# Will this change to a Trainium2 kernel pass its check?

The kernel runs 3 model parts in a row (tinystar, lstm, stablelm) on the 8 cores of one Trainium2 chip. It is written with Tile and Bass and kept as a source tree under src/, which a build step joins into one file. The check builds it, runs it in the instruction-level simulator with the race detector on, and compares the outputs with a reference. The source before the change passes.

## The change

~~~diff
--- a/src/duet.py
+++ b/src/duet.py
@@ -11,8 +11,12 @@
         self.own, self.vectors, self.ins = lanes.dma(), vectors, ins
     def turn(self, n):
         return lambda s: self.keys.turn(s, n)
-    def pump(self, n):
-        return lambda s: self.stream.pump(s, n)
+    def pump(self, n, behind=False):
+        def piece(s):
+            if behind:
+                s.sp.wait(s.dve, s.dve.n)
+            self.stream.pump(s, n)
+        return piece
     def drive(self, i, quarters, step=(0, 1)):
         return lambda s: cell.drive(s, self.arena, self.c, self.ls, i, quarters, step)
     def second_drive(self, s):
@@ -26,12 +30,16 @@
         return piece
     def own_inputs(self, s):
         project.own_columns(s, self.c, self.ls, s.dve)
-    def product(self, i):
-        return lambda s: project.product(s, self.arena, self.c, self.ls, i, 7)
-    def turned_rows(self, i):
-        return lambda s: project.turned(s, self.arena, self.c, self.ls, i, 7)
-    def first_rows(self, s):
-        project.first_rows(s, self.arena, self.c, self.ls, 6)
+    def own_rows(self, *steps):
+        def piece(s):
+            for n in steps:
+                project.rows(s, self.arena, self.c, self.ls, n, 7, s.act)
+        return piece
+    def first_rows(self, n):
+        def piece(s):
+            project.rows(s, self.arena, self.c, self.ls, n, 7, s.dve)
+            project.first_rows(s, self.arena, self.ls, n, 6)
+        return piece
     def statistics(self, s):
         heads.statistics(s, self.sl)
     def own_columns(self, s):
@@ -64,14 +72,14 @@
         low, high = (0, 1), (2, 3)
         return (
             (self.second_drive, self.pump(3), self.drive(1, low), self.turn(6)),
-            (self.drive(1, high), self.own_inputs, self.columns, self.pump(2), self.drive(2, low), self.turn(2), self.decode.prepare),
-            (self.product(0), self.drive(2, (2,)), self.first_rows, self.pump(2), self.drive(2, (3,)), self.turned_rows(0), self.turn(4)),
+            (self.drive(1, high), self.own_inputs, self.columns, self.pump(2), self.first_rows(0), self.drive(2, low), self.turn(2), self.decode.prepare),
+            (self.first_rows(1), self.pump(2, behind=True), self.drive(2, high), self.turn(4)),
             (self.statistics, self.drive(3, low + high)),
             (self.own_columns, self.pump(2), self.qkv(0), self.qkv(1), self.rotate),
-            (self.pump(4), self.queries, self.product(1), self.scores(0), self.turned_rows(1), self.rows(0)),
-            (self.pump(4), self.product(2), self.scores(1), self.scores(2), self.rows(1), self.weigh(0), self.weigh(1), self.rows(2), self.spread(0), self.spread(1)),
+            (self.pump(4), self.queries, self.own_rows(2, 3), self.scores(0), self.rows(0)),
+            (self.pump(4), self.own_rows(4, 5), self.scores(1), self.scores(2), self.rows(1), self.weigh(0), self.weigh(1), self.rows(2), self.spread(0), self.spread(1)),
             (self.scores(3), self.rows(3), self.weigh(2), self.weigh(3), self.qkv(2), self.mixed(0), self.mixed(1), self.spread(2),
-             self.taken(0), self.finished(0), self.spread(3), self.mixed(2), self.mixed(3)),
+             self.taken(0), self.finished(0), self.spread(3), self.own_rows(6), self.mixed(2), self.mixed(3)),
         )
     def sends(self):
         ls, sl, out = self.ls, self.sl, self.outputs
@@ -97,13 +105,10 @@
         with Section(lanes, "mix") as s:
             self.taken(1)(s)
             self.finished(1)(s)
-            self.turned_rows(2)(s)
-            self.product(3)(s)
+            self.own_rows(7)(s)
         for half in range(2):
             self.exchange.gather(sl.mixall[half][:].rearrange("p r u b -> p r (u b)"), sl.mixt[half][:].rearrange("p u b -> p (u b)"))
         output.run(lanes, arena, sl, 0)
-        with Section(lanes, "rows") as s:
-            self.turned_rows(3)(s)
         output.run(lanes, arena, sl, 1)
         rows = [outputs.rows(ls, i) for i in (2, 3)]
         last = [(sl.y2all[half][part], sl.y2[half][part], lambda r, half=half, part=part: sl.y2all[half][part, r, :], range(8))
--- a/src/lstm/load.py
+++ b/src/lstm/load.py
@@ -9,11 +9,12 @@
     return view[:, bass.ds(pid, 1)]
 def loads(ins, c, p):
     bias = ins["lstm_b_in"].rearrange("(o g c u) -> o g c u", o=1, g=4, c=8)
-    b_in = Load(p.b_in, *((p.b_in[0:1, q * P:(q + 1) * P], bias[:, q, bass.ds(c.pid, 1), :].rearrange("o c u -> o (c u)")) for q in range(4)))
+    b_row = own(c.pid, ins["lstm_b_o"].rearrange("(o c n) -> o c n", o=1, c=8)).rearrange("o c n -> o (c n)")
+    b_in = Load(p.b_in, *((p.b_in[0:1, q * P:(q + 1) * P], bias[:, q, bass.ds(c.pid, 1), :].rearrange("o c u -> o (c u)")) for q in range(4)),
+                (p.b_in[0:1, 4 * P:], b_row))
     c0 = own(c.pid, ins["lstm_c0"].rearrange("b (c u) -> b c u", c=8)).rearrange("b c u -> b (c u)")
-    b_row = own(c.pid, ins["lstm_b_o"].rearrange("(o c n) -> o c n", o=1, c=8)).rearrange("o c n -> o (c n)")
     w_own = own(c.pid, ins["lstm_w_o"].rearrange("(k p) (c u) -> p c k u", p=P, c=8)).rearrange("p c k u -> p (c k) u")
     h0 = [Load(t, (t[:], ins["lstm_h0"][:, i * HID // 2:(i + 1) * HID // 2])) for i, t in enumerate(p.h0)]
     return [gate_columns(c.pid, p.w_back, ins["lstm_w_back"]), gate_columns(c.pid, p.w_in, ins["lstm_w_in"]), *h0, Load(p.c0, (p.c0[:], c0)),
-            Load(p.b_row, (p.b_row[:], b_row)), b_in, Load(p.w_own, (p.w_own[:], w_own))]
+            b_in, Load(p.w_own, (p.w_own[:], w_own))]
 
--- a/src/lstm/plan.py
+++ b/src/lstm/plan.py
@@ -18,13 +18,12 @@
         self.gate = act.take("ls_gate", [P, 4, SEQS], F32)
         self.prod = act.take("ls_prod", [P, 2, SEQS], F32)
         self.xsend = act.take("ls_xsend", [P, STEPS, FT, PER], BF16)
-        self.yt = act.take("ls_yt", [P, 2, SEQS], BF16)
         self.y1 = [act.take(f"ls_y1{i}", [SEQS, 2, P], BF16) for i in range(4)]
         self.y0 = arena.region("act", skip=46080).take("y0", [P, FT * P], BF16)
         const = arena.region("const", skip=11 * 1024)
         self.w_own = const.take("ls_w_own", [P, KT, P], BF16)
-        self.b_in = const.take("ls_b_in", [P, 4 * P], BF16)
-        self.b_own = const.take("ls_b_own", [P, 1], F32)
+        self.b_in = const.take("ls_b_in", [P, 5 * P], BF16)
+        self.natural = const.take("ls_natural", [SEQS, SEQS], BF16)
         raw = arena.region("raw")
         self.w_in = raw.take("ls_w_in", [P, KT, 4 * P], BF16)
         self.w_back = raw.take("ls_w_back", [P, KT, 4 * P], BF16)
@@ -32,6 +31,5 @@
         self.h0 = [keys.take(f"ls_h0{i}", [SEQS, HID // 2], BF16) for i in range(2)]
         late = arena.region("ring", skip=62 * 1024)
         self.c0 = late.take("ls_c0", [SEQS, P], BF16)
-        self.b_row = late.take("ls_b_row", [1, P], BF16)
         self.first = late.take("ls_first", [P, P], BF16)
 
--- a/src/lstm/project.py
+++ b/src/lstm/project.py
@@ -1,44 +1,38 @@
 import concourse.bass as bass
 from src.common import moves
-from src.common.types import P, Act
+from src.common.types import P
 from src.lstm.config import AHEAD, FT, KT, PER, SEQS
+FIRST = (slice(0, SEQS), slice(SEQS, P))
 def own_columns(s, c, p, lane):
+    copy = s.lanes.nc.scalar.copy if lane is s.act else s.lanes.nc.vector.tensor_copy
     for i, n in enumerate(AHEAD):
         src = p.xt[i][:].rearrange("p r (n f b) -> p n f r b", f=FT, b=PER)[:, :, bass.ds(c.pid % FT, 1)]
         out = p.xown[:, i:i + n, :].rearrange("p n (f r b) -> p n f r b", f=1, r=8)
-        lane.mark((s.lanes.nc.scalar.copy if lane is s.act else s.lanes.nc.vector.tensor_copy)(out, src))
-    s.done(lane, p.xown, *p.xt)
-def product(s, arena, c, p, i, bank):
-    nc = s.lanes.nc
-    ps = arena.bank(bank)[:, 0:2 * SEQS]
+        lane.mark(copy(out, src))
+    lane.mark(copy(p.natural[:].rearrange("p (b r) -> p r b", r=8), c.ident[0:SEQS, 0:SEQS].rearrange("p (r b) -> p r b", r=8)))
+    s.done(lane, p.xown, p.natural, c.ident, *p.xt)
+def rows(s, arena, c, p, n, bank, lane):
+    nc, i, t = s.lanes.nc, *divmod(n, 2)
+    ps = arena.bank(bank)[0:SEQS, 0:P]
     s.claim(s.pe, bank)
     for k in range(KT):
-        nc.tensor.matmul(ps, lhsT=p.w_own[:, k, :], rhs=p.state[i][:, :, k, :], start=k == 0, stop=False)
-    last = nc.tensor.matmul(ps, lhsT=c.ident[:], rhs=p.xown[:, 2 * i:2 * i + 2, :], start=False, stop=True)
-    s.act.wait(s.pe, s.pe.mark(last))
-    s.claim(s.act, "yt read")
-    for t in range(2):
-        out, src = p.yt[:, t, :].rearrange("p (b r) -> p r b", r=8), ps[:, t * SEQS:(t + 1) * SEQS].rearrange("p (r b) -> p r b", r=8)
-        last = nc.scalar.activation(out, src, Act.Identity, bias=p.b_own[:, 0:1])
-    n = s.act.mark(last)
-    s.give(bank, s.act)
-    s.give("yt", s.act, n)
-    s.done(s.pe, p.w_own, p.state[i], p.xown, c.ident, arena.pairs[bank // 2])
-    s.done(s.act, p.yt, p.b_own, arena.pairs[bank // 2])
-def turned(s, arena, c, p, i, bank):
-    ps = arena.bank16(bank)[0:SEQS, 0:2 * P]
-    s.claim(s.pe, bank, "yt")
-    n = moves.turn(s, c, ps, [p.yt[:, t, :] for t in range(2)])
-    s.give("yt read", s.pe, n)
-    s.give(bank, s.act, moves.copy_after(s, s.act, p.y1[i][:].rearrange("p t u -> p (t u)"), ps, (s.pe, n)))
-    s.done(s.pe, p.yt, c.ident, arena.pairs[bank // 2])
-    s.hand(s.act, p.y1[i])
-    s.done(s.act, arena.pairs[bank // 2])
-def first_rows(s, arena, c, p, bank):
-    ps = arena.bank16(bank)[:, 0:P]
-    s.claim(s.pe, bank, "yt")
-    n = moves.turn(s, c, ps, [p.yt[:].rearrange("p t b -> p (t b)")[:, 0:P]])
-    s.give(bank, s.dve, moves.copy_after(s, s.dve, p.first[:], ps, (s.pe, n)))
-    s.done(s.pe, p.yt)
+        nc.tensor.matmul(ps, lhsT=p.state[i][:, t, k, :], rhs=p.w_own[:, k, :], start=k == 0, stop=False)
+    nc.tensor.matmul(ps, lhsT=p.xown[:, n, :], rhs=c.ident[:], start=False, stop=False)
+    k = s.pe.mark(nc.tensor.matmul(ps, lhsT=c.ones[:, 0:SEQS], rhs=p.b_in[:, 4 * P:], start=False, stop=True))
+    s.done(s.pe, p.w_own, p.state[i], p.xown, p.b_in, c.ident, c.ones, arena.pairs[bank // 2])
+    k = moves.copy_after(s, lane, p.y1[i][:, t, :], ps, (s.pe, k))
+    s.give(bank, lane, k)
+    s.give(("rows", n), lane, k)
+    s.hand(lane, p.y1[i])
+    s.done(lane, arena.pairs[bank // 2])
+def first_rows(s, arena, p, n, bank):
+    nc, part = s.lanes.nc, FIRST[n]
+    ps = arena.bank(bank)[part, 0:P]
+    s.claim(s.pe, bank, ("rows", n))
+    n = s.pe.mark(nc.tensor.matmul(ps, lhsT=p.natural[:, 0:part.stop - part.start], rhs=p.y1[0][:, n, :], start=True, stop=True))
+    s.give(bank, s.dve, moves.copy_after(s, s.dve, p.first[part, :], ps, (s.pe, n)))
+    s.hand(s.pe, p.y1[0])
+    s.done(s.pe, p.natural, arena.pairs[bank // 2])
     s.hand(s.dve, p.first)
+    s.done(s.dve, arena.pairs[bank // 2])
 
--- a/src/lstm/start.py
+++ b/src/lstm/start.py
@@ -29,12 +29,10 @@
     moves.copy_after(s, s.dve, by_core(p.h0t[:]), natural(ps[:, 0:KT * SEQS]), (s.pe, n))
     s.hand(s.dve, p.h0t)
     ps = arena.bank16(5)
-    nc.tensor.transpose(ps[:, 0:SEQS], p.c0[:], c.ident[0:SEQS, 0:SEQS])
-    n = s.pe.mark(nc.tensor.transpose(ps[:, SEQS:SEQS + 1], p.b_row[:], c.ident[0:1, 0:1]))
+    n = s.pe.mark(nc.tensor.transpose(ps[:, 0:SEQS], p.c0[:], c.ident[0:SEQS, 0:SEQS]))
     moves.copy_after(s, s.act, by_core(p.cell[0][:].unsqueeze(1)), natural(ps[:, 0:SEQS]), (s.pe, n))
-    moves.copy(s, s.act, p.b_own[:], ps[:, SEQS:SEQS + 1])
     cell.fold(s, p)
-    s.done(s.pe, *p.h0, p.c0, p.b_row, c.ident, arena.pairs[2])
+    s.done(s.pe, *p.h0, p.c0, c.ident, arena.pairs[2])
     s.done(s.dve, arena.pairs[2])
-    s.done(s.act, p.cell[0], p.b_own, arena.pairs[2])
+    s.done(s.act, p.cell[0], arena.pairs[2])
 
--- a/src/outputs.py
+++ b/src/outputs.py
@@ -5,21 +5,21 @@
     def __init__(self, nc, outs, pid):
         self.nc, self.outs, self.pid = nc, outs, pid
         self.y0 = nc.dram_tensor("y0all", [P, 8, D], BF16)
-        self.y1 = [nc.dram_tensor(f"y1all{i}", [SEQS, 8, 2 * P], BF16) for i in range(STEPS // 2)]
+        self.y1 = [nc.dram_tensor(f"y1all{i}", [SEQS, 2, 8 * P], BF16) for i in range(STEPS // 2)]
     def buffers(self):
         return [self.y0[:, :, :], *(t[:, :, :] for t in self.y1)]
     def tokens(self, ls, *cores):
         return self.y0[:, cores[0]:cores[-1] + 1, :], ls.y0[:], lambda r: self.y0[:, r, :], cores
     def rows(self, ls, i):
-        return self.y1[i][:, :, :], ls.y1[i][:].rearrange("b t u -> b (t u)"), lambda r: self.y1[i][:, r, :], range(8)
+        return self.y1[i][:, :, :], ls.y1[i][:], lambda r: self.y1[i][:, :, r * P:(r + 1) * P], range(8)
     def store_tokens(self):
         self.nc.sync.dma_start(out=self.outs[0].rearrange("(i c) d -> i c d", c=8), in_=self.y0[:, :, :], max_dma_last_dim=512,
                                cond=self.pid < 1)
     def store_rows(self, i):
-        for k in range(2):
-            first = (2 * i + k) * SEQS
-            rows = self.outs[1][first:first + SEQS, :].rearrange("b (r u) -> b r u", u=P)
-            self.nc.sync.dma_start(out=rows, in_=self.y1[i][:, :, k * P:(k + 1) * P], cond=self.pid < 1)
+        for t in range(2):
+            first = (2 * i + t) * SEQS
+            rows = self.outs[1][first:first + SEQS, :].rearrange("(b r) n -> r b n", r=8)
+            self.nc.sync.dma_start(out=rows, in_=self.y1[i][:, t, :].rearrange("(r b) n -> r b n", r=8), cond=self.pid < 1)
     def store_last(self, y2, half):
         rows = slice(half * 64, half * 64 + 64)
         self.nc.sync.dma_start(out=self.outs[2][rows, :], in_=y2[rows].rearrange("b r n -> b (r n)"), cond=self.pid < 1)
--- a/src/schedule.py
+++ b/src/schedule.py
@@ -28,11 +28,11 @@
     for i, slot in ((0, 5), (2, 2), (4, 3), (6, 4)):
         for load in values[i:i + 2]:
             load.over(slots[slot])
-    w_back, w_in, h0a, h0b, c0, b_row, b_in, w_own = lstm_load.loads(ins, c, ls)
+    w_back, w_in, h0a, h0b, c0, b_in, w_own = lstm_load.loads(ins, c, ls)
     for slot, loads in ((0, w_q), (1, w_k), (6, (c0, *w_v))):
         for load in loads:
             load.over(slots[slot])
-    return [*first, *second[:3], w_back, w_in, h0a, h0b, b_in, w_own, *second[3:], c0, b_row, *values[:2], *keys[:12], *w_q, *keys[12:15], *w_v, *w_k,
+    return [*first, *second[:3], w_back, w_in, h0a, h0b, b_in, w_own, *second[3:], c0, *values[:2], *keys[:12], *w_q, *keys[12:15], *w_v, *w_k,
             keys[15], *values[2:12], *w_o, *values[12:]]
 def run(tc, ins, outs):
     nc = tc.nc
--- a/src/tinystar/layers.py
+++ b/src/tinystar/layers.py
@@ -3,7 +3,7 @@
 def run(lanes, arena, c, p, stream, exchange, ins, vectors, y, tail, keys):
     gap = start.run(lanes, arena, c, p, stream, ins, *vectors)
     for l in range(LAYERS):
-        project.run(lanes, arena, c, p, l, stream, ((5, 0), (2, 4))[l])
+        project.run(lanes, arena, c, p, l, stream, ((5, 0), (2, 3))[l])
         exchange.gather(p.kvall[l][:], p.kv[:])
         if l == 0:
             start.later(lanes, arena, c, p, gap)
~~~

## Review

The diff rewrites the duet pieces, adds project.rows, whose copy runs on a lane given to it, and adds a wait and give/claim keys. This look opens src/duet.py to learn in which order the pieces run.

~~~text
$ cat -n src/duet.py | sed -n '1,80p'
1	from src.common import norm
2	from src.common.order import Section
3	from src.common.types import Act
4	from src.common.warm import warm
5	from src.lstm import cell, project, start, steps
6	from src.stablelm import attend, heads, load, output
7	class Duet:
8	    def __init__(self, lanes, arena, c, ls, sl, keys, stream, exchange, ins, vectors):
9	        self.lanes, self.arena, self.c, self.ls, self.sl, self.stream, self.exchange = lanes, arena, c, ls, sl, stream, exchange
10	        self.keys, self.decode = keys, attend.Decode(lanes.nc, arena, c, sl)
11	        self.own, self.vectors, self.ins = lanes.dma(), vectors, ins
12	    def turn(self, n):
13	        return lambda s: self.keys.turn(s, n)
14	    def pump(self, n):
15	        return lambda s: self.stream.pump(s, n)
16	    def drive(self, i, quarters, step=(0, 1)):
17	        return lambda s: cell.drive(s, self.arena, self.c, self.ls, i, quarters, step)
18	    def second_drive(self, s):
19	        self.drive(0, range(4), (1,))(s)
20	    def columns(self, s):
21	        load.columns(s, self.arena, self.c, self.sl, 4)
22	    def warm(self, n):
23	        def piece(s):
24	            warm(s, self.arena, 5, self.c.ident[:], self.ls.w_back[:, 0, :], n)
25	            s.done(s.pe, self.c.ident)
26	        return piece
27	    def own_inputs(self, s):
28	        project.own_columns(s, self.c, self.ls, s.dve)
29	    def product(self, i):
30	        return lambda s: project.product(s, self.arena, self.c, self.ls, i, 7)
31	    def turned_rows(self, i):
32	        return lambda s: project.turned(s, self.arena, self.c, self.ls, i, 7)
33	    def first_rows(self, s):
34	        project.first_rows(s, self.arena, self.c, self.ls, 6)
35	    def statistics(self, s):
36	        heads.statistics(s, self.sl)
37	    def own_columns(self, s):
38	        load.own_input(s, self.c, self.sl, self.own)
39	    def qkv(self, part):
40	        return lambda s: heads.project(s, self.arena, self.c, self.sl, part)
41	    def rotate(self, s):
42	        heads.rotate(s, self.sl)
43	    def queries(self, s):
44	        heads.spread(s, self.arena, self.c, self.sl, self.decode)
45	    def scores(self, g):
46	        return lambda s: self.decode.scores(s, g)
47	    def rows(self, *groups):
48	        return lambda s: self.decode.rows(s, *groups)
49	    def weigh(self, g):
50	        return lambda s: self.decode.weigh(s, g)
51	    def spread(self, g):
52	        return lambda s: self.decode.spread(s, g)
53	    def mixed(self, g):
54	        return lambda s: self.decode.mix(s, g)
55	    def taken(self, half):
56	        def piece(s):
57	            self.decode.take(s, 2 * half)
58	            self.decode.take(s, 2 * half + 1)
59	            self.decode.new_weights(s, half)
60	        return piece
61	    def finished(self, half):
62	        return lambda s: self.decode.finish(s, half)
63	    def pieces(self):
64	        low, high = (0, 1), (2, 3)
65	        return (
66	            (self.second_drive, self.pump(3), self.drive(1, low), self.turn(6)),
67	            (self.drive(1, high), self.own_inputs, self.columns, self.pump(2), self.drive(2, low), self.turn(2), self.decode.prepare),
68	            (self.product(0), self.drive(2, (2,)), self.first_rows, self.pump(2), self.drive(2, (3,)), self.turned_rows(0), self.turn(4)),
69	            (self.statistics, self.drive(3, low + high)),
70	            (self.own_columns, self.pump(2), self.qkv(0), self.qkv(1), self.rotate),
71	            (self.pump(4), self.queries, self.product(1), self.scores(0), self.turned_rows(1), self.rows(0)),
72	            (self.pump(4), self.product(2), self.scores(1), self.scores(2), self.rows(1), self.weigh(0), self.weigh(1), self.rows(2), self.spread(0), self.spread(1)),
73	            (self.scores(3), self.rows(3), self.weigh(2), self.weigh(3), self.qkv(2), self.mixed(0), self.mixed(1), self.spread(2),
74	             self.taken(0), self.finished(0), self.spread(3), self.mixed(2), self.mixed(3)),
75	        )
76	    def sends(self):
77	        ls, sl, out = self.ls, self.sl, self.outputs
78	        first = lambda cores, *rows: [lambda: self.exchange.to_first(*(out.rows(ls, i) for i in rows), kept=[out.tokens(ls, *cores)])]
79	        steps = [first((0, 1)), first((2, 3)), [lambda: self.exchange.gather(sl.x[:], ls.first[:])], first((4,)), first((5,), 0), first((6,)),
80	                 first((7,), 1) + [lambda: out.store_rows(0)]]
~~~

The lines gave the piece order per step and showed sends: y1 pair 0 leaves in the fifth group and pair 1 in the seventh. This look reads the rest of src/duet.py: how do pieces, sends and lstm steps interleave?

~~~text
$ cat -n src/duet.py | sed -n '76,130p'
76	    def sends(self):
77	        ls, sl, out = self.ls, self.sl, self.outputs
78	        first = lambda cores, *rows: [lambda: self.exchange.to_first(*(out.rows(ls, i) for i in rows), kept=[out.tokens(ls, *cores)])]
79	        steps = [first((0, 1)), first((2, 3)), [lambda: self.exchange.gather(sl.x[:], ls.first[:])], first((4,)), first((5,), 0), first((6,)),
80	                 first((7,), 1) + [lambda: out.store_rows(0)]]
81	        return steps + [[out.store_tokens, lambda: out.store_rows(1)]]
82	    def run(self, outputs):
83	        self.outputs = outputs
84	        lanes, arena, c, ls, sl = self.lanes, self.arena, self.c, self.ls, self.sl
85	        start.send_inputs(ls, self.exchange)
86	        with Section(lanes, "start_state") as s:
87	            start.start_state(s, arena, c, ls)
88	            c.table(s, Act.Exp)
89	            load.small(s, self.ins, sl, self.vectors)
90	            self.keys.turn(s, 6)
91	        for n, (pieces, sends) in enumerate(zip(self.pieces(), self.sends())):
92	            steps.run(lanes, arena, c, ls, n, self.exchange, pieces, sends)
93	            if n == 3:
94	                norm.power(lanes, c, sl, self.exchange.cc.last_trigger)
95	                with Section(lanes, "centre") as s:
96	                    heads.turned(s, arena, c, sl)
97	        with Section(lanes, "mix") as s:
98	            self.taken(1)(s)
99	            self.finished(1)(s)
100	            self.turned_rows(2)(s)
101	            self.product(3)(s)
102	        for half in range(2):
103	            self.exchange.gather(sl.mixall[half][:].rearrange("p r u b -> p r (u b)"), sl.mixt[half][:].rearrange("p u b -> p (u b)"))
104	        output.run(lanes, arena, sl, 0)
105	        with Section(lanes, "rows") as s:
106	            self.turned_rows(3)(s)
107	        output.run(lanes, arena, sl, 1)
108	        rows = [outputs.rows(ls, i) for i in (2, 3)]
109	        last = [(sl.y2all[half][part], sl.y2[half][part], lambda r, half=half, part=part: sl.y2all[half][part, r, :], range(8))
110	                for half, part in enumerate((slice(0, 64), slice(64, 128)))]
111	        self.exchange.to_first(rows[0], last[0], rows[1], last[1], settle=ls.y0[:])
112	        for i in (2, 3):
113	            outputs.store_rows(i)
114	        for half in range(2):
115	            outputs.store_last(sl.y2all[half], half)
~~~

src/duet.py line 2 imports Section from src.common.order, and the changed code leans on its claim, give, hand and done. This look asks where those are defined and what state they keep.

~~~text
$ grep -rnE '.*' src/common/order.py
1:class Lane:
2:    def __init__(self, engine, sem):
3:        self.engine, self.sem, self.n, self.seen = engine, sem, 0, {}
4:    def mark(self, inst, by=1):
5:        inst.then_inc(self.sem, by)
6:        self.n += by
7:        return self.n
8:    def wait(self, other, n):
9:        if n > self.seen.get(other, 0):
10:            self.engine.wait_ge(other.sem, n)
11:            self.seen[other] = n
12:    def wait_self(self):
13:        self.wait(self, self.n)
14:class Lanes:
15:    def __init__(self, tc, dmas):
16:        nc = tc.nc
17:        self.tc, self.nc = tc, nc
18:        self.spare = [tc.alloc_semaphore(f"dma{i}") for i in range(dmas)]
19:        self.pe = Lane(nc.tensor, tc.alloc_semaphore("lane_pe"))
20:        self.act = Lane(nc.scalar, tc.alloc_semaphore("lane_act"))
21:        self.dve = Lane(nc.vector, tc.alloc_semaphore("lane_dve"))
22:        self.pool = Lane(nc.gpsimd, tc.alloc_semaphore("lane_pool"))
23:        self.sp = Lane(nc.sync, None)
24:        self.dmas = []
25:    def dma(self):
26:        lane = Lane(None, self.spare.pop(0))
27:        self.dmas.append(lane)
28:        return lane
29:class Section:
30:    def __init__(self, lanes, name):
31:        self.lanes, self.name, self.keys, self.credits, self.arrivals = lanes, name, {}, {}, {}
32:        self.ends, self.hands, self.banks = {}, [], {}
33:        self.pe, self.act, self.dve, self.pool, self.sp = lanes.pe, lanes.act, lanes.dve, lanes.pool, lanes.sp
34:    def _all(self):
35:        return [self.pe, self.act, self.dve, self.pool, self.sp, *self.lanes.dmas]
36:    def __enter__(self):
37:        for lane in self._all():
38:            lane.n, lane.seen = 0, {}
39:        self.guard = self.lanes.tc.tile_critical(name=self.name, done=self.keys)
40:        self.guard.__enter__()
(76 lines in all)
~~~

Lane.wait skips a wait whose count was already seen, and __enter__ (lines 36-40) resets every lane's count per Section. This look reads the end of src/common/order.py: what do claim, give, hand, done and __exit__ do, and where are the semaphores cleared?

~~~text
$ cat -n src/common/order.py | sed -n '36,76p'
36	    def __enter__(self):
37	        for lane in self._all():
38	            lane.n, lane.seen = 0, {}
39	        self.guard = self.lanes.tc.tile_critical(name=self.name, done=self.keys)
40	        self.guard.__enter__()
41	        return self
42	    def done(self, lane, *tensors):
43	        self.banks.update({(lane, t.name): (lane.n, t) for t in tensors if t.name.startswith("banks")})
44	        self.ends.setdefault(lane, {}).update((t.name, t) for t in tensors if not t.name.startswith("banks"))
45	    def hand(self, lane, *tensors, skip=0):
46	        self.hands.append((lane, lane.n + skip, tensors))
47	    def alone(self, c, lane, *tensors):
48	        self.hand(lane, *tensors)
49	        lane.mark(lane.engine.copy(c.spark[:], c.minus_half[:]) if lane is self.act else lane.engine.engine_nop())
50	    def early(self, lane, *tensors):
51	        lane.engine.clobber_nop([lane.engine.lower_ap(t[:]) for t in tensors])
52	    def give(self, what, lane, n=None):
53	        self.credits.setdefault(what, []).append((lane, lane.n if n is None else n))
54	    def claim(self, lane, *what):
55	        for one in what:
56	            for other, n in self.credits.pop(one, ()):
57	                lane.wait(other, n)
58	    def arrived(self, lane, tensor):
59	        for dma, n in self.arrivals.get(tensor.name, ()):
60	            lane.wait(dma, n)
61	    def load(self, lane, out, in_, *tensors, engine=None, run=None):
62	        cap = {"max_dma_last_dim": run} if run else {}
63	        n = lane.mark((engine or self.lanes.nc.sync).dma_start(out=out, in_=in_, **cap), 16)
64	        if tensors:
65	            self.done(lane, *tensors)
66	        return n
67	    def __exit__(self, *args):
68	        if args[0] is None:
69	            for (lane, _), (n, bank) in self.banks.items():
70	                self.keys.setdefault((lane.sem, n), []).append(bank[:])
71	            for lane, n, tensors in self.hands:
72	                self.keys.setdefault((lane.sem, min(n, lane.n)), []).extend(t[:] for t in tensors)
73	            for lane in self._all():
74	                if lane.n:
75	                    self.keys.setdefault((lane.sem, lane.n), []).extend(t[:] for t in self.ends.get(lane, {}).values())
76	        return self.guard.__exit__(*args)
~~~

Lines 42-76 showed that hand records the lane's count for its tiles, claim pops credits inside one Section, and nothing there clears a semaphore, which leaves that question to tile_critical. src/duet.py line 92 calls steps.run with the pieces; does each step open its own Section, and when do sends start?

~~~text
$ cat -n src/lstm/steps.py | sed -n '1,40p'
1	from src.common.order import Section
2	from src.common.warm import warm
3	from src.lstm import cell
4	def run(lanes, arena, c, p, n, exchange, pieces, after):
5	    i, t = divmod(n, 2)
6	    with Section(lanes, f"step{n}") as s:
7	        s.early(s.pe, arena.pairs[i % 2])
8	        s.early(s.act, p.gate, p.prod, arena.pairs[i % 2])
9	        s.early(s.dve, p.gate, p.prod, *p.cell, p.send[t])
10	        if n == 0:
11	            for q in cell.ORDER:
12	                cell.back(s, arena, p, 0, 0, q, p.h0t)
13	            warm(s, arena, 4, c.ident[:], p.w_back[:, 0, :], 8)
14	            s.done(s.pe, c.ident)
15	            def add(q):
16	                cell.drive(s, arena, c, p, 0, (q,), (0,))
17	                return s.pe.n
18	            state = p.h0t
19	        else:
20	            state = p.state[(n - 1) // 2]
21	            add = lambda q: s.pe.mark(cell.back(s, arena, p, i, t, q, state[:, (n - 1) % 2]))
22	        cell.advance(s, arena, p, i, t, add)
23	        s.give(p.w_back.name, s.pe)
24	        s.done(s.pe, p.w_back, arena.pairs[i % 2])
25	        s.hand(s.pe, state)
26	        s.sp.wait(s.dve, s.dve.n)
27	        for piece in pieces:
28	            piece(s)
29	    exchange.gather(p.state[i][:, t], p.send[t][:])
30	    for piece in after:
31	        piece()
~~~

Each step opens its own Section; sends follow it, so state n is gathered after step n and rows(n) of the diff comes later. Hazards opened: rhs p.b_in[:, 4 * P:] with c.ones, of which partition 0 alone is loaded by the diff; const and act offsets after b_in, natural and yt; PSUM banks 6 and 7; partition starts at SEQS. Which lines place and read these?

~~~text
$ grep -rnE 'b_in\b|\bones\b|^(SEQS|P|KT|FT|PER|STEPS|HID|AHEAD)\b|region\("(const|act)"|ls_y1|\.y1\b|\.first\b|SEQS, .*=|self\.ident' src
src/duet.py:79:        steps = [first((0, 1)), first((2, 3)), [lambda: self.exchange.gather(sl.x[:], ls.first[:])], first((4,)), first((5,), 0), first((6,)),
src/outputs.py:8:        self.y1 = [nc.dram_tensor(f"y1all{i}", [SEQS, 8, 2 * P], BF16) for i in range(STEPS // 2)]
src/outputs.py:10:        return [self.y0[:, :, :], *(t[:, :, :] for t in self.y1)]
src/outputs.py:14:        return self.y1[i][:, :, :], ls.y1[i][:].rearrange("b t u -> b (t u)"), lambda r: self.y1[i][:, r, :], range(8)
src/outputs.py:21:            rows = self.outs[1][first:first + SEQS, :].rearrange("b (r u) -> b r u", u=P)
src/outputs.py:22:            self.nc.sync.dma_start(out=rows, in_=self.y1[i][:, :, k * P:(k + 1) * P], cond=self.pid < 1)
src/tinystar/config.py:3:KT = D // 128
src/tinystar/start.py:31:    gap = arena.region("act", skip=36 * 1024).take("gap", [P, 2 * P], F32)
src/tinystar/plan.py:6:        act = arena.region("act")
src/tinystar/plan.py:11:        act = arena.region("act", skip=12 * 1024)
src/tinystar/plan.py:35:        self.tokens = arena.region("act", skip=37 * 1024).take("ts_tokens", [P, D], BF16)
src/tinystar/plan.py:36:        const = arena.region("const", skip=2048)
src/tinystar/plan.py:38:        late = arena.region("act", skip=43904)
src/tinystar/ffn.py:22:    n = s.pe.mark(nc.tensor.matmul(out, lhsT=c.ones[:, 0:P], rhs=p.rows[l][:, row + part.start:row + part.stop], start=False, stop=stop))
src/tinystar/ffn.py:82:        s.done(s.pe, *x, p.mix, p.rows[l], c.ones, c.ident)
src/tinystar/ffn.py:104:        s.done(s.pe, p.ht, p.htx[l], *downs, p.hid, *p.x, p.rows[l], c.ones, c.ident, *pairs)
src/tinystar/ffn.py:122:        s.done(s.pe, p.hid, p.partx, *p.x, p.rows[l], c.ident, c.ones)
src/schedule.py:31:    w_back, w_in, h0a, h0b, c0, b_row, b_in, w_own = lstm_load.loads(ins, c, ls)
src/schedule.py:35:    return [*first, *second[:3], w_back, w_in, h0a, h0b, b_in, w_own, *second[3:], c0, b_row, *values[:2], *keys[:12], *w_q, *keys[12:15], *w_v, *w_k,
src/schedule.py:43:        tinystar_load.first(s, ins, c, ts, lanes.dma())
src/schedule.py:44:    c = Consts(lanes, arena, first, (*ts.rows, ls.b_in, sl.bias))
src/common/consts.py:7:        region = arena.region("const")
src/common/consts.py:8:        self.ident = region.take("ident", [P, P], BF16)
src/common/consts.py:9:        self.ones = region.take("ones", [P, 2 * P], BF16)
src/common/consts.py:12:        ident32 = self.ident32 = region.take("ident32", [P, P], F32)
src/common/consts.py:23:            s.dve.mark(nc.vector.memset(self.ones[:], 1.0))
src/common/consts.py:30:            s.dve.mark(nc.vector.tensor_copy(self.ident[:], ident32[:]))
src/common/consts.py:32:            s.done(s.dve, self.ident, self.ones, self.minus_half, ident32, *rows)
src/common/types.py:5:P = 128
src/lstm/config.py:1:STEPS, SEQS, HID = 8, 96, 1024
src/lstm/config.py:2:KT = HID // 128
src/lstm/config.py:3:FT = 6
src/lstm/config.py:6:AHEAD = (1, STEPS - 1)
src/lstm/project.py:33:    s.give(bank, s.act, moves.copy_after(s, s.act, p.y1[i][:].rearrange("p t u -> p (t u)"), ps, (s.pe, n)))
src/lstm/project.py:35:    s.hand(s.act, p.y1[i])
src/lstm/project.py:41:    s.give(bank, s.dve, moves.copy_after(s, s.dve, p.first[:], ps, (s.pe, n)))
src/lstm/project.py:43:    s.hand(s.dve, p.first)
src/lstm/cell.py:20:            last = nc.tensor.matmul(out, lhsT=p.b_in[:, q * P:(q + 1) * P], rhs=c.ones[:, 0:SEQS], start=False, stop=False, skip_group_check=True)
src/lstm/cell.py:22:    s.done(s.pe, p.w_in, p.b_in, *(p.xt[min(2 * i + t, 1)] for t in steps), c.ones, arena.pairs[i % 2])
src/lstm/plan.py:8:        early = arena.region("act", skip=3072)
(64 lines in all)
~~~

c.ones is filled with 1.0 and ls.b_in goes to Consts as a row; SEQS is 96, so the partition starts are 0 and 96. ls const starts at 11264: w_own 2048, b_in 1280, natural 192 bytes end at 14784. Which regions and takes of src/stablelm/plan.py lie beside them and beside act?

~~~text
$ grep -rnE 'region\(|const\.take|act\.take|late\.take|early\.take|def (region|take|bank|bank16)|SIZE|1024[,)]|skip|memset\(row' src/stablelm/plan.py
7:        const = arena.region("const", skip=14 * KB + 512)
8:        self.rows = const.take("sl_rows", [2 * KT, P], BF16)
9:        self.vec = const.take("sl_vec", [P, 2 * KT], F32)
10:        self.bias = const.take("sl_bias", [P, 3 * OWN], BF16)
11:        self.cs16 = const.take("sl_cs16", [P, 4, ROT], BF16)
12:        self.cs = const.take("sl_cs", [P, 4, ROT], F32)
13:        self.stack = const.take("sl_stack", [P, OWN // HEADS], BF16)
14:        self.place = const.take("sl_place", [P, PER], F32)
15:        self.quarter = const.take("sl_quarter", [P, GROUPS], F32)
16:        self.w = [arena.region("ring", skip=skip * KB).take(f"sl_w{n}", [P, KT, OWN], BF16) for n, skip in (("q", 0), ("k", 9), ("v", 54))]
17:        self.w_o = arena.region("ring", skip=9 * KB).take("sl_w_o", [P, KT, OWN], BF16)
18:        keys = arena.region("keys")
20:        keys = arena.region("keys", skip=P)
22:        places = [(name, skip + at) for name, skip in VALUES for at in (0, 4 * KB)]
23:        self.values = [arena.region(name, skip=skip).take(f"sl_v{i}", [P, CHUNK, RUN], BF16) for i, (name, skip) in enumerate(places)]
24:        early = arena.region("act")
25:        self.x = early.take("sl_x", [P, 8, P], BF16)
26:        self.xown = early.take("sl_xown", [P, OWN], BF16)
27:        self.st = early.take("sl_st", [P, 2, 6], F32)
28:        self.mv = early.take("sl_mv", [P, 2], F32)
29:        self.rstd = early.take("sl_rstd", [P, 1], F32)
30:        self.stat = early.take("sl_stat", [P, 8, GROUPS], F32)
31:        self.ht = arena.region("act", skip=26112).take("sl_ht", [P, KT, P], BF16)
32:        early = arena.region("act", skip=26112 + 4 * KB)
33:        self.qkv = early.take("sl_qkv", [P, 3 * OWN], F32)
34:        self.rot = early.take("sl_rot", [P, 2, 8 * 2 * ROT], F32)
35:        self.qd = early.take("sl_qd", [P, OWN], BF16)
36:        self.qx = early.take("sl_qx", [P, 2, HEADS, BATCH], BF16)
37:        assert early.at <= arena.region("act", skip=36 * KB).at
38:        late = arena.region("act", skip=8 * KB)
39:        self.y2all = [late.take(f"sl_y2all{i}", [P, 8, OWN], BF16) for i in range(2)]
40:        self.xn = arena.region("act", skip=43904).take("sl_xn", [P, HALF], BF16)
41:        dead = arena.region("const", skip=2 * KB)
47:        assert dead.at <= arena.region("const", skip=11 * KB).at
48:        late = arena.region("act", skip=16 * KB)
49:        self.m1 = late.take("sl_m1", [P, HEADS, P], BF16)
50:        self.mix32 = late.take("sl_mix32", [P, OWN], F32)
51:        self.mixb = late.take("sl_mixb", [P, OWN], BF16)
52:        self.mixt = [late.take(f"sl_mixt{i}", [P, 2, P // 2], BF16) for i in range(2)]
53:        self.y2 = [late.take(f"sl_y2{i}", [P, OWN], BF16) for i in range(2)]
(42 lines in all)
~~~

sl const starts at 14 * 1024 + 512 = 14848, behind the 14784 reached by natural, so const does not collide as long as take adds no padding. sl.x sits at act 0, sl.ht at 26112, sl.y2all at 8 KB. Where do xsend and y1 land in src/lstm/plan.py, once yt is gone?

~~~text
$ cat -n src/lstm/plan.py | sed -n '1,38p'
1	from src.common.types import BF16, F32, P
2	from src.lstm.config import AHEAD, FT, HID, KT, PER, SEQS, STEPS
3	class Plan:
4	    def inputs(self, n, k):
5	        src = self.xt[0] if n == 0 else self.xt[1]
6	        return src[:].rearrange("p r (n f b) -> p n f r b", f=FT, b=PER)[:, max(n - 1, 0), k]
7	    def __init__(self, arena):
8	        early = arena.region("act", skip=3072)
9	        self.xt = [early.take(f"ls_xt{i}", [P, 8, n * FT * PER], BF16) for i, n in enumerate(AHEAD)]
10	        act = arena.region("act", skip=12 * 1024)
11	        self.state = [act.take(f"ls_state{i}", [P, 2, KT, SEQS], BF16) for i in range(4)]
12	        h0t = act.at
13	        self.h0t = act.take("ls_h0t", [P, KT, SEQS], BF16)
14	        self.xown = arena.place("ls_xown", [P, STEPS, SEQS], BF16, h0t)
15	        act = arena.region("act", skip=36 * 1024)
16	        self.send = [act.take(f"ls_send{i}", [P, SEQS], BF16) for i in range(2)]
17	        self.cell = [act.take(f"ls_cell{i}", [P, SEQS], F32) for i in range(2)]
18	        self.gate = act.take("ls_gate", [P, 4, SEQS], F32)
19	        self.prod = act.take("ls_prod", [P, 2, SEQS], F32)
20	        self.xsend = act.take("ls_xsend", [P, STEPS, FT, PER], BF16)
21	        self.yt = act.take("ls_yt", [P, 2, SEQS], BF16)
22	        self.y1 = [act.take(f"ls_y1{i}", [SEQS, 2, P], BF16) for i in range(4)]
23	        self.y0 = arena.region("act", skip=46080).take("y0", [P, FT * P], BF16)
24	        const = arena.region("const", skip=11 * 1024)
25	        self.w_own = const.take("ls_w_own", [P, KT, P], BF16)
26	        self.b_in = const.take("ls_b_in", [P, 4 * P], BF16)
27	        self.b_own = const.take("ls_b_own", [P, 1], F32)
28	        raw = arena.region("raw")
29	        self.w_in = raw.take("ls_w_in", [P, KT, 4 * P], BF16)
30	        self.w_back = raw.take("ls_w_back", [P, KT, 4 * P], BF16)
31	        keys = arena.region("keys", skip=60 * 1024 + P)
32	        self.h0 = [keys.take(f"ls_h0{i}", [SEQS, HID // 2], BF16) for i in range(2)]
33	        late = arena.region("ring", skip=62 * 1024)
34	        self.c0 = late.take("ls_c0", [SEQS, P], BF16)
35	        self.b_row = late.take("ls_b_row", [1, P], BF16)
36	        self.first = late.take("ls_first", [P, P], BF16)
~~~

y1 lands at 41472 to 43520 and sl.xn starts at 43904, so the bytes are clear; y1 reuses bytes of yt. A sharper hazard: own_columns writes xown and natural on DVE in group 1, and rows(0) now reads xown on PE in that same Section with only a claim of bank 7. The diff's pieces put self.columns, which calls load.columns (src/duet.py line 21), between them; does it make PE wait for DVE?

~~~text
$ grep -rnE '.*' src/stablelm/load.py
1:import concourse.bass as bass
2:from src.common.stream import Load, split
3:from src.common.types import P, Alu
4:from src.stablelm.config import CHUNK, E, GROUPS, KT, OWN, PER
5:def small(s, ins, p, lane):
6:    act = s.lanes.nc.scalar
7:    for n, name in enumerate(("stablelm_g_a", "stablelm_b_a")):
8:        s.load(lane, p.rows[n * KT:(n + 1) * KT, :], ins[name].rearrange("(r p) -> r p", p=P), engine=act)
9:    for n, name in enumerate(("stablelm_b_q", "stablelm_b_k", "stablelm_b_v")):
10:        s.load(lane, p.bias[0:1, n * OWN:(n + 1) * OWN], ins[name].rearrange("(o n) -> o n", o=1), engine=act)
11:    for n, name in enumerate(("stablelm_cos", "stablelm_cos", "stablelm_sin", "stablelm_sin")):
12:        s.load(lane, p.cs16[:, n, :], ins[name][0:1, :].partition_broadcast(P).rearrange("p o n -> p (o n)"), engine=act)
13:    s.done(lane, p.rows, p.bias, p.cs16)
14:def columns(s, arena, c, p, bank):
15:    nc, n = s.lanes.nc, 2 * KT
16:    ps = arena.bank16(bank)[:, 0:n]
17:    k = s.pe.mark(nc.tensor.transpose(ps, p.rows[:], c.ident[0:n, 0:n]))
18:    s.dve.mark(nc.vector.tensor_copy(p.cs[:], p.cs16[:]))
19:    for h in range(2):
20:        rows = slice(h * E, (h + 1) * E)
21:        s.dve.mark(nc.vector.tensor_copy(p.stack[rows, :], c.ident[rows, rows]))
22:    s.dve.mark(nc.vector.memset(p.quarter[:], 0.0))
23:    s.dve.wait_self()
24:    s.dve.mark(nc.vector.tensor_scalar(p.cs[:, 2, :], p.cs[:, 2, :], -1.0, None, Alu.mult))
25:    for g in range(GROUPS):
26:        rows = slice(g * PER, (g + 1) * PER)
27:        s.dve.mark(nc.vector.tensor_copy(p.place[rows, :], c.ident[rows, rows]))
28:        s.dve.mark(nc.vector.memset(p.quarter[rows, g:g + 1], 1.0))
29:    s.dve.wait(s.pe, k)
30:    s.dve.mark(nc.vector.tensor_copy(p.vec[:], ps))
31:    s.done(s.pe, p.rows, arena.pairs[bank // 2])
32:    s.done(s.dve, p.vec, p.cs, p.cs16, p.stack, p.place, p.quarter, c.ident, arena.pairs[bank // 2])
33:def cache(tensors, src, copies):
34:    view = lambda b: src[b:b + CHUNK].rearrange("b h (hi lo) e -> (h hi) b (lo e)", lo=4)
35:    return [Load(t, *copies(t[:], view(CHUNK * i))) for i, t in enumerate(tensors)]
36:def weights(ins, p):
37:    view = lambda name, ks: ins["stablelm_w_" + name].rearrange("(k p) n -> p k n", p=P)[:, ks]
38:    halves = (slice(0, KT // 2), slice(KT // 2, KT))
39:    return [[Load(t, *split(t[:, ks], view(name, ks), 4)) for ks in halves] for t, name in zip((*p.w, p.w_o), "qkvo")]
40:def own_input(s, c, p, lane):
(42 lines in all)
~~~

load.columns lines 14-32 did not make PE wait for DVE: DVE waits for PE. Nothing read so far orders rows(0) on PE after the DVE copies into xown and natural. Which waits, gives and claims exist in src/lstm, and can cell.advance or drive supply a PE wait on DVE or a credit for bank 7 at that place?

~~~text
$ grep -rnE '(\.|^ *)(pe\.wait|dve\.wait)\(|claim\(|give\(|def (drive|advance|back|pump|own_columns)|tensor\.wait' src/lstm
src/lstm/start.py:8:        s.pe.wait(*ready[h])
src/lstm/project.py:5:def own_columns(s, c, p, lane):
src/lstm/project.py:14:    s.claim(s.pe, bank)
src/lstm/project.py:19:    s.claim(s.act, "yt read")
src/lstm/project.py:24:    s.give(bank, s.act)
src/lstm/project.py:25:    s.give("yt", s.act, n)
src/lstm/project.py:30:    s.claim(s.pe, bank, "yt")
src/lstm/project.py:32:    s.give("yt read", s.pe, n)
src/lstm/project.py:33:    s.give(bank, s.act, moves.copy_after(s, s.act, p.y1[i][:].rearrange("p t u -> p (t u)"), ps, (s.pe, n)))
src/lstm/project.py:39:    s.claim(s.pe, bank, "yt")
src/lstm/project.py:41:    s.give(bank, s.dve, moves.copy_after(s, s.dve, p.first[:], ps, (s.pe, n)))
src/lstm/cell.py:11:def drive(s, arena, c, p, i, quarters, steps=(0, 1)):
src/lstm/cell.py:13:    s.claim(s.pe, ("gates", i % 2))
src/lstm/cell.py:23:def back(s, arena, p, i, t, q, state):
src/lstm/cell.py:28:def advance(s, arena, p, i, t, add):
src/lstm/cell.py:35:            s.pe.wait(s.act, read[over[q]])
src/lstm/cell.py:39:            s.dve.wait(s.act, read[q])
src/lstm/cell.py:42:            s.dve.wait(s.act, read[q])
src/lstm/cell.py:46:    s.give(("gates", i % 2), s.act)
src/lstm/cell.py:50:    s.dve.wait(s.act, read[OUT])
src/lstm/cell.py:54:    s.dve.wait(s.act, n)
src/lstm/steps.py:23:        s.give(p.w_back.name, s.pe)
~~~

This look follows self.pump in src/duet.py to stream.pump. Does src/common/stream.py, between own_inputs and first_rows(0), ever make PE wait for DVE, or does it wait on the sync side alone?

~~~text
$ grep -rnE '.*' src/common/stream.py
1:RING = 10
2:RUN, LONG = 512, 1536
3:def split(out, in_, n):
4:    return [(out[:, i:i + n], in_[:, i:i + n]) for i in range(0, out.shape[1], n)]
5:class Load:
6:    def __init__(self, tensor, *copies, run=None):
7:        self.tensor, self.copies, self.names, self.run = tensor, copies, [tensor.name], run
8:    def over(self, *tensors):
9:        self.names += [t.name for t in tensors]
10:        return self
11:class Slots:
12:    def __init__(self, tensors):
13:        self.tensors, self.put, self.got = tensors, 0, 0
14:    def free(self, s, *tensors):
15:        s.hand(s.pe, *tensors)
16:        for t in tensors:
17:            s.give(t.name, s.pe)
18:    def load(self, view, run=RUN):
19:        self.put += 1
20:        t = self.tensors[(self.put - 1) % len(self.tensors)]
21:        return Load(t, *split(t[:], view, 1 if run == RUN else 2), run=run)
22:    def halves(self, low, high, run=RUN):
23:        load, n = self.load(low), 1 if run == RUN else 2
24:        half = load.tensor.shape[0] // 2
25:        return Load(load.tensor, *split(load.tensor[0:half], low, n), *split(load.tensor[half:], high, n), run=run)
26:    def take(self):
27:        self.got += 1
28:        return self.tensors[(self.got - 1) % len(self.tensors)]
29:class Stream:
30:    def __init__(self, lanes):
31:        self.lanes = lanes
32:        self.rings = [lanes.dma() for i in range(RING)]
33:        self.loads, self.sent = [], 0
34:    def add(self, loads):
35:        self.loads += loads
36:    def pump(self, s, n=1):
37:        for load in self.loads[self.sent:self.sent + n]:
38:            lane = self.rings[self.sent % RING]
39:            s.sp.wait(lane, lane.n)
40:            s.claim(s.sp, *load.names)
(45 lines in all)
~~~

stream.py line 39 makes the sync lane wait for a ring's DMA lane and line 40 claims for the sync lane; neither line puts a wait on PE, and the cell.py hits in the lstm list (lines 13 and 46, line 35) put PE behind ACT, not behind DVE. So the lane code read gives rows(0) no wait for xown. The remaining question is whether Tile itself adds waits between engines inside a tile_critical; which doc lines say so?

~~~text
$ grep -rnE 'tile_critical|[Ii]nside a critical|critical section' docs
(library or docs, not printed)
~~~

The page on Tile, 02-tile.md line 118, answers it: a tile_critical body is raw Bass, and Tile puts no waits between the instructions of that body. Thus own_columns on DVE and rows(0) on PE, both in Section step1, have no wait between them in the lines read. The check is to show whether the race detector reports xown.

## Verdict

1. The change moves the first use of xown from product(0) in Section step2 to rows(0) in step1, behind own_inputs (duet.py group 1).
2. Before, own_columns wrote xown on DVE in step1 and PE read it in step2; s.done(lane, p.xown) let Tile order the Sections (order.py 42-44, 73-75).
3. Now both lie in one Section. Tile adds no waits between the instructions of its body. rows(0) claims bank 7 alone; no src/lstm or stream.py line read gives bank 7 in step1 before it. load.columns (14-32) makes DVE wait for PE, not the reverse; cell.py waits of PE are on ACT; stream.py 39-40 make only the sync engine wait. The xown matmul can meet the DVE copy: the race fires.
4. natural is covered: first_rows claims ("rows", 0), a later DVE count.
5. Bias: c.ones is 1.0 (consts.py 23) and b_in is passed as a row to Consts; its zeroing is likely, not read.
6. Const: 11264 + 2048 + 1280 + 192 = 14784, below 14848. Act: y1 ends at 43520, below 43904.
7. State n is gathered after step n, before rows(n) in later groups.
8. Open: the (2, 3) loads in layers.py, to_first with the new y1 views, bank 7 in attend, turn and prepare, and the wait of pump(behind=True), which likely cannot block. The race weighs most.

Forecast: data race.

## The check

~~~text
tile_stack_tinystar_lstm_stablelm.py: 35 modules, 1711 lines
E   concourse.bass_interp.WorkerRaceCondition: Worker process crashed during simulation: 1 (exit code 1), 2 (exit code 1), 3 (exit code 1), 4 (exit code 1), 5 (exit code 1), 6 (exit code 1), 7 (exit code 1), 8 (exit code 1)
E   Worker 1 raised bass_rust.RaceCondition: Single-core race (core 0)
E   READ(timed_kernel/ls_xown_151) without proper synchronization with prior op WRITE(timed_kernel/ls_xown_151) which is DVE instruction #172, but this READ is only synchronized with DVE instructions through #160.
E   Prior Instruction I-3136 : DVE TensorCopy wait:S[DMAHOSTGEN3_88]>=32 out=[dt.bfloat16@timed_kernel/ls_xown_151_set:[[768, 128], [1, 96]]] in=[dt.bfloat16@timed_kernel/ls_xt0_144_set:R[DVE_tmp_10492][[576, 128], [72, 8], [1, 12]]]  update:S[lane_dve]++1 layer=timed_kernel
E   Current Instruction I-3168 :  PE Matmult out=[dt.float32@banks67_set+512:[[1024, 96], [1, 128]]] in=[dt.bfloat16@timed_kernel/ident_264_set:[[128, 128], [1, 128]], dt.bfloat16@timed_kernel/ls_xown_151_set:[[768, 128], [1, 96]]] start_tensor_calc=False stop_tensor_calc=False tile_size=(128, 128) tile_position=(0, 0)  layer=timed_kernel
E   Prior WRITE AP: PhysicalAccessPattern(ap=[[768, 128], [1, 96]], offset=0, dtype=dt.bfloat16, dynamic_ap_info=None, memref='timed_kernel/ls_xown_151', memsetref='timed_kernel/ls_xown_151_set', shape_register=None, bass_ap=None)
E   Current READ AP: PhysicalAccessPattern(ap=[[768, 128], [1, 96]], offset=0, dtype=dt.bfloat16, dynamic_ap_info=None, memref='timed_kernel/ls_xown_151', memsetref='timed_kernel/ls_xown_151_set', shape_register=None, bass_ap=None)
E   Shadow view of prior WRITE:959
E   Shadow view of current READ:959
E   Prior Instruction Traceback:
E     File "test_sim_stack_tinystar_lstm_stablelm.py", line 1161, in test_tile_stack_tinystar_lstm_stablelm
E       _rtest()
E     File "test_sim_stack_tinystar_lstm_stablelm.py", line 867, in test_tile_stack_tinystar_lstm_stablelm
E       _ret = tile_stack_tinystar_lstm_stablelm_kernel(tc, ins, outs)
E     File "src/main.py:10, in tile_stack_tinystar_lstm_stablelm_kernel
E       schedule__run(tc, ins, outs)
E     File "src/schedule.py:52, in schedule__run
E       duet__Duet(lanes, arena, c, ls, sl, keys, stream, exchange, ins, vectors[0]).run(outputs)
E     File "src/duet.py:100, in run
E       lstm_steps__run(lanes, arena, c, ls, n, self.exchange, pieces, sends)
E     File "src/lstm/steps.py:28, in lstm_steps__run
E       piece(s)
E     File "src/duet.py:32, in own_inputs
E       lstm_project__own_columns(s, self.c, self.ls, s.dve)
E     File "src/lstm/project.py:11, in lstm_project__own_columns
E       lane.mark(copy(out, src))
E   Current Instruction Traceback:
E     File "test_sim_stack_tinystar_lstm_stablelm.py", line 1161, in test_tile_stack_tinystar_lstm_stablelm
E       _rtest()
E     File "test_sim_stack_tinystar_lstm_stablelm.py", line 867, in test_tile_stack_tinystar_lstm_stablelm
E       _ret = tile_stack_tinystar_lstm_stablelm_kernel(tc, ins, outs)
E     File "src/main.py:10, in tile_stack_tinystar_lstm_stablelm_kernel
E       schedule__run(tc, ins, outs)
E     File "src/schedule.py:52, in schedule__run
E       duet__Duet(lanes, arena, c, ls, sl, keys, stream, exchange, ins, vectors[0]).run(outputs)
E     File "src/duet.py:100, in run
E       lstm_steps__run(lanes, arena, c, ls, n, self.exchange, pieces, sends)
E     File "src/lstm/steps.py:28, in lstm_steps__run
E       piece(s)
E     File "src/duet.py:40, in piece
...
E     File "src/lstm/project.py:20, in lstm_project__rows
E       nc.tensor.matmul(ps, lhsT=p.xown[:, n, :], rhs=c.ident[:], start=False, stop=False)
E   caused by RuntimeError: in instruction I-3168: OpDebugInfo(OpDebugInfoData { op_name: None, tensorizer_id: None, filename: Some("tile_stack_tinystar_lstm_stablelm.py"), lineno: Some(395), bass_funcname: Some("lstm_project__rows"), kernel_name: Some("test_tile_stack_tinystar_lstm_stablelm:timed_kernel"), 
E   (The other workers' errors are in this exception's `raised`, and on stderr.)
1 failed
~~~

## Finding the cause

The run showed the predicted race: PE read xown while it had synchronized with DVE only through instruction 160, and the write was DVE instruction 172. What does the check say once own_columns gives its final DVE count under a key and rows claims it on PE before its matmuls?

The race detector names ls_xown: the write is the DVE TensorCopy of own_columns (src/lstm/project.py line 11), the read is the PE matmul in rows (line 20) with lhsT=p.xown[:, n, :]. In src/duet.py the change put first_rows(0) into the group of step1, behind own_inputs in the same Section, while product(0) read xown one Section later, where Tile ordered it. Between two instructions of one Section on different engines only the kernel's own waits and drains count, and rows claims only the bank on PE. A credit from own_columns, claimed in rows, makes PE wait for the last DVE copy, natural included; in later Sections the key is empty and costs nothing.

~~~diff
--- a/src/lstm/project.py
+++ b/src/lstm/project.py
@@ -10,11 +10,12 @@
         out = p.xown[:, i:i + n, :].rearrange("p n (f r b) -> p n f r b", f=1, r=8)
         lane.mark(copy(out, src))
     lane.mark(copy(p.natural[:].rearrange("p (b r) -> p r b", r=8), c.ident[0:SEQS, 0:SEQS].rearrange("p (r b) -> p r b", r=8)))
+    s.give("own columns", lane)
     s.done(lane, p.xown, p.natural, c.ident, *p.xt)
 def rows(s, arena, c, p, n, bank, lane):
     nc, i, t = s.lanes.nc, *divmod(n, 2)
     ps = arena.bank(bank)[0:SEQS, 0:P]
-    s.claim(s.pe, bank)
+    s.claim(s.pe, bank, "own columns")
     for k in range(KT):
         nc.tensor.matmul(ps, lhsT=p.state[i][:, t, k, :], rhs=p.w_own[:, k, :], start=k == 0, stop=False)
     nc.tensor.matmul(ps, lhsT=p.xown[:, n, :], rhs=c.ident[:], start=False, stop=False)
~~~

PE waits for the DVE count of the last own_columns copy before rows(0), so the race on ls_xown should be gone. DVE needs nothing from rows(0) to reach that count, so no cycle arises. The check likely passes, though the (2, 3) loads and the new y1 views were not read to the end.

~~~text
tile_stack_tinystar_lstm_stablelm.py: 35 modules, 1712 lines
Relative error of output 0 in the simulator: 4.566e-03
Relative error of output 1 in the simulator: 4.888e-03
Relative error of output 2 in the simulator: 5.971e-03
1 passed
~~~

The fix was run again with one part left out at a time (lines of the changed kernel):
- src/lstm/project.py:13: needed; without it: E   concourse.bass_interp.WorkerRaceCondition: Worker process crashed during simulation: 1 (exit code 1), 2 (exit code 1), 3 (exit code 1), 4 (exit code 1), 5 (exit code 1), 6 (exit code 1), 7 (exit c
- src/lstm/project.py:17: needed; without it: E   concourse.bass_interp.WorkerRaceCondition: Worker process crashed during simulation: 1 (exit code 1), 2 (exit code 1), 3 (exit code 1), 4 (exit code 1), 5 (exit code 1), 7 (exit code 1)

## Why

In src/duet.py the change placed first_rows(0) behind own_inputs in the pieces of step1, so both ran in one Section. The DVE copy in own_columns (src/lstm/project.py) writes ls_xown, and the PE matmul in rows reads it; rows claimed only its bank on PE. The RaceCondition says that this read was synchronized with DVE only through instruction #160, while the write was #172. Before the change, product(0) read xown in step2, one Section after the write. With a give after the copies in own_columns and a claim of the same key on PE in rows, the check passed; leaving out either part brought back a WorkerRaceCondition. To carry away: the PE read of xown held in a Section after the DVE write, or in the same Section with a wait on the copies' count, and failed in the same Section without that wait.

Read before the verdict: src/duet.py:1-80, src/duet.py:76-130, src/common/order.py:36-76, src/lstm/steps.py:1-40, src/lstm/plan.py:1-38.
